# Will this change to a Trainium2 kernel pass its check?

The kernel runs 3 model parts in a row (beit, qwen317, starcoder3) on the 8 cores of one Trainium2 chip. It is written with Tile and Bass and kept as a source tree under src/, which a build step joins into one file. The check builds it, runs it in the instruction-level simulator with the race detector on, and compares the outputs with a reference. The source before the change passes.

## The change

~~~diff
--- a/src/beit/attention.py
+++ b/src/beit/attention.py
@@ -26,7 +26,7 @@
     return k.t.bp[:, u // 2 % 2, u % 2, :]
 def turn(k, n, u, e):
     k.nc.tensor.wait_ge(k.s.sp, u + 1)
-    flip(k, n, probs(k, u), 5)
+    flip(k, n, probs(k, u), range(5))
     (by_act if e else by_dve)(k, k.t.bpts[:, e, :], narrow16(k, n)[:, :640], (k.s.pn, n + 1), k.s.fn[n % 4])
 def mix(k, n, n0):
     nc, s, t = k.nc, k.s, k.t
--- a/src/beit/mlp.py
+++ b/src/beit/mlp.py
@@ -42,7 +42,7 @@
     nc.scalar.wait_ge(s.pn, n + 1)
     nc.scalar.activation(k.t.bhr[:, i % 2, :], narrow(k, n), AF.Gelu_apprx_tanh).then_inc(s.fn[n % 4], 1)
 def turn(k, at, i, made, copy=by_dve):
-    project.turn(k, at.n, k.t.bhr[:, i % 2, :], 4, k.t.bhidt[:, i % 2, :], (k.s.fn[made % 4], made // 4 + 1), copy)
+    project.turn(k, at.n, k.t.bhr[:, i % 2, :], range(4), k.t.bhidt[:, i % 2, :], (k.s.fn[made % 4], made // 4 + 1), copy)
     return at._replace(n=at.n + 1)
 def down(k, at, m, i, turned, sent, halves=(0, 1)):
     t = k.t
--- a/src/beit/qkv.py
+++ b/src/beit/qkv.py
@@ -72,7 +72,7 @@
 def turn_heads(k, m, n, made):
     nc, s, t = k.nc, k.s, k.t
     nc.tensor.wait_ge(s.fn[made % 4], made // 4 + 1)
-    flip(k, n, t.bqkv[:, m, :256], 2)
+    flip(k, n, t.bqkv[:, m, :256], range(2))
     nc.scalar.wait_ge(s.pn, n + 1)
     for e in range(2):
         rows = slice(64 * e, 64 * e + 64)
--- a/src/common/matmul.py
+++ b/src/common/matmul.py
@@ -9,12 +9,12 @@
 def accumulate_begin(k, out, left, right, n):
     for j in range(n):
         k.nc.tensor.matmul(out, left(j), right(j), start=j == 0, stop=False)
-def flip(k, n, rows, count):
+def flip(k, n, rows, blocks):
     nc, s = k.nc, k.s
     bank = narrow16(k, n)
     nc.tensor.wait_ge(s.fn[n % 4], n // 4)
-    for i in range(count):
-        last = nc.tensor.transpose(bank[:, i * 128:i * 128 + 128], rows[:, i * 128:i * 128 + 128], k.t.ident[:])
+    for i, b in enumerate(blocks):
+        last = nc.tensor.transpose(bank[:, i * 128:i * 128 + 128], rows[:, b * 128:b * 128 + 128], k.t.ident[:])
     last.then_inc(s.pn, 1)
 def fold(k, n, parts, chunks):
     nc, s = k.nc, k.s
--- a/src/common/project.py
+++ b/src/common/project.py
@@ -1,17 +1,22 @@
 from src.common.arena import narrow16, wide
 from src.common.evac import by_act, by_dve
-from src.common.matmul import accumulate, flip
-def turn(k, n, rows, count, out, ready, copy=by_dve):
+from src.common.matmul import accumulate, accumulate_begin, flip
+def turn(k, n, rows, blocks, out, ready, copy=by_dve):
     k.nc.tensor.wait_ge(*ready)
-    flip(k, n, rows, count)
-    copy(k, out, narrow16(k, n)[:, :128 * count], (k.s.pn, n + 1), k.s.fn[n % 4])
-def down(k, w, left, right, n, out, after=(), halves=(0, 1)):
+    flip(k, n, rows, blocks)
+    copy(k, out[:, 128 * blocks[0]:128 * blocks[-1] + 128], narrow16(k, n)[:, :128 * len(blocks)], (k.s.pn, n + 1), k.s.fn[n % 4])
+def down(k, w, left, right, n, out, after=(), halves=(0, 1), early=0, between=None):
     nc, s = k.nc, k.s
+    part = lambda h: slice(512 * h, 512 * h + 512)
+    if 0 in halves:
+        nc.tensor.wait_ge(s.fw[w % 2], 2 * (w // 2))
+    if early:
+        for h in halves:
+            accumulate_begin(k, wide(k, w)[:, part(h)], left, lambda c: right(c, part(h)), early)
+        between()
     for h in halves:
-        if h == 0:
-            nc.tensor.wait_ge(s.fw[w % 2], 2 * (w // 2))
-        cols = slice(512 * h, 512 * h + 512)
-        accumulate(k, wide(k, w)[:, cols], left, lambda c: right(c, cols), n).then_inc(s.pw, 1)
+        cols = part(h)
+        accumulate(k, wide(k, w)[:, cols], left, lambda c: right(c, cols), n, first=early).then_inc(s.pw, 1)
         for gate in after:
             (nc.scalar if h else nc.vector).wait_ge(*gate)
         (by_act if h else by_dve)(k, out[:, cols], wide(k, w)[:, cols], (s.pw, 2 * w + 1 + h), s.fw[w % 2])
--- a/src/common/rows.py
+++ b/src/common/rows.py
@@ -1,14 +1,15 @@
-from src.common.arena import narrow
+from src.common.arena import narrow16
 def rows(k, at, y, out, ready, copies):
     nc, s = k.nc, k.s
     _, t, c = y.shape
     nc.tensor.wait_ge(*ready)
-    for i in range(c // 4):
-        n, h, half = at.n + i, i // 2, i % 2
+    for h in range(c // 8):
+        n = at.n + h
         nc.tensor.wait_ge(s.fn[n % 4], n // 4)
         for j in range(8):
-            last = nc.tensor.matmul(narrow(k, n)[:t, j::8], y[:, :, h * 8 + j], k.t.ident[:, 64 * half:64 * half + 64], start=True, stop=True)
+            last = nc.tensor.transpose(narrow16(k, n)[:t, j * 128:j * 128 + 128], y[:, :, h * 8 + j], k.t.ident[:])
         last.then_inc(s.pn, 1)
-        copies[i % 2](k, out[:, i * 512:i * 512 + 512], narrow(k, n)[:t, :], (s.pn, n + 1), s.fn[n % 4])
-    return at._replace(n=at.n + c // 4)
+        copies[h % 2](k, out[:, h * 1024:h * 1024 + 1024].rearrange("t (p j) -> t p j", j=8),
+                      narrow16(k, n)[:t, :].rearrange("t (j p) -> t p j", j=8), (s.pn, n + 1), s.fn[n % 4])
+    return at._replace(n=at.n + c // 8)
 
--- a/src/common/stream.py
+++ b/src/common/stream.py
@@ -18,7 +18,8 @@
 def by_features(dst, w, h):
     rows = w.rearrange("(h p j) n -> h j p n", p=128, j=8)
     return [(dst[:, j, :], rows[h, j]) for j in range(8)]
-def by_rows(dst, w, block):
-    rows, cols = w.rearrange("(c p) n -> c p n", p=128), slice(1024 * block, 1024 * block + 1024)
-    return [(dst[:, c, cols], rows[c, :, cols]) for c in range(rows.shape[0])]
+def by_rows(dst, w, block, to=None):
+    part = lambda b: slice(1024 * b, 1024 * b + 1024)
+    rows = w.rearrange("(c p) n -> c p n", p=128)
+    return [(dst[:, c, part(block if to is None else to)], rows[c, :, part(block)]) for c in range(rows.shape[0])]
 
--- a/src/order/qwen.py
+++ b/src/order/qwen.py
@@ -53,38 +53,44 @@
     at = b_mlp.down(k, at, 2, 4, turned2, 33)
     return at, done, at.w - 1
 def mlp(k, at, attention_done, beit_down):
-    nc, s, t = k.nc, k.s, k.t
+    nc, s = k.nc, k.s
     nc.sync.wait_ge(*attention_done)
     stream.issue(k, qwen.loads(k, 4, (s.got[13], 16)))
     stream.issue(k, star.loads(k, 0, ()))
     stream.issue(k, star.loads(k, 1, ((s.got[15], 16),)))
+    step, turned = [at], []
+    def turn(m, made):
+        def stage():
+            turned.append(step[0].n)
+            step[0] = q_mlp.turn(k, step[0], m, made, 0)
+        return stage
     w = at.w
     for i in range(2):
         for h in range(2):
-            q_mlp.block(k, w + i, w, 0, i, h, 13)
+            q_mlp.block(k, w + i, w, 0, i, h, 13, turn(0, w + 1) if i and h else None)
             if (i, h) == (0, 0):
-                at = q_tok.enter_sum(k, at, 1, 11)
+                step[0] = q_tok.enter_sum(k, step[0], 1, 11)
             if (i, h) == (0, 1):
                 norm.table(k)
-                at = q_tok.enter_finish(k, at, 1, 14)
-    at = q_mlp.down(k, at._replace(w=w + 2), 0, w + 1, 10)
+                step[0] = q_tok.enter_finish(k, step[0], 1, 14)
+    at = q_mlp.down(k, step[0]._replace(w=w + 2), 0, w + 1, turned[0], 10)
     q_attn.send(k, 15, 0, (at.w - 2, at.w - 1))
     nc.gpsimd.wait_ge(s.got[15], 16)
     b_mlp.send(k, 12, REST, [beit_down])
     w = at.w
     for h in range(2):
         q_mlp.block(k, w, w, 1, 0, h, 14)
-    q_mlp.block(k, w + 1, w, 1, 1, 0, 14)
+    stream.issue(k, star.loads(k, 2, ((s.pw, 2 * w + 2),)), 5)
+    stream.issue(k, star.loads(k, 3, ((s.pw, 2 * w + 4),)), 5)
     norm.table(k)
     n = at.n
-    at = s_tok.arrive_sum(k, q_tok.leave(k, at, 0, 15), 0, n)
-    step = [at]
+    step[0] = s_tok.arrive_sum(k, q_tok.leave(k, at, 0, 15), 0, n)
     def center():
         step[0] = s_tok.arrive_center(k, step[0], 0)
-    q_mlp.block(k, w + 1, w, 1, 1, 1, 14, center)
-    at = s_tok.arrive_finish(k, step[0]._replace(w=w + 2), 0, 17)
-    stream.issue(k, star.loads(k, 2, ((s.pw, 2 * at.w), (s.got[17], 16))))
-    at = q_mlp.down(k, at, 1, w + 1, 11)
+    q_mlp.block(k, w + 1, w, 1, 1, 0, 14, center)
+    step[0] = s_tok.arrive_finish(k, step[0], 0, 17)
+    q_mlp.block(k, w + 1, w, 1, 1, 1, 14, turn(1, w + 1))
+    at = q_mlp.down(k, step[0]._replace(w=w + 2), 1, w + 1, turned[1], 11)
     nc.gpsimd.wait_ge(s.sent[12], 16)
     q_attn.send(k, 16, 1, (at.w - 2, at.w - 1))
     nc.gpsimd.wait_ge(s.pw, 2 * at.w)
--- a/src/order/star.py
+++ b/src/order/star.py
@@ -8,43 +8,57 @@
 from src.starcoder3 import mlp as s_mlp, tokens as s_tok
 def mlp(k, at):
     nc, s, t = k.nc, k.s, k.t
+    step, turned = [at], []
+    def turn(m, made):
+        def stage():
+            turned.append(step[0].n)
+            step[0] = s_mlp.turn(k, step[0], m, made, 0)
+        return stage
+    def rest(m, made, more=lambda at: at):
+        def stage():
+            n = step[0].n
+            step[0] = more(s_mlp.turn(k, step[0], m, made, 1))
+            nc.tensor.wait_ge(s.fn[n % 4], n // 4 + 1)
+        return stage
+    def arrive(at):
+        n = at.n
+        return s_tok.arrive_sum(k, q_tok.leave(k, at, 1, 16), 1, n)
     w = at.w
-    for h in range(2):
-        s_mlp.block(k, w, 0, h, 17)
-    turned = at.n
-    at = s_mlp.turn(k, at._replace(w=w + 1), 0, w)
+    s_mlp.block(k, w, 0, 0, 17)
+    s_mlp.block(k, w, 0, 1, 17, turn(0, w))
     norm.table(k)
-    n = at.n
-    at = s_tok.arrive_sum(k, q_tok.leave(k, at, 1, 16), 1, n)
-    y1_done = (s.fn[n % 4], n // 4 + 1)
     for eng in (nc.scalar, nc.vector):
         for x in (15, 16):
             eng.wait_ge(s.sent[x], 16)
     nc.gpsimd.wait_ge(s.credit[1], 16)
+    y1_done = (s.fn[(step[0].n + 1) % 4], (step[0].n + 1) // 4 + 1)
+    at = s_mlp.down(k, step[0]._replace(w=w + 1), 0, 0, turned[0], 21, between=rest(0, w, arrive))
+    at = step[0]._replace(w=at.w)
+    at = s_mlp.down(k, at, 0, 1, turned[0], 22, (0,))
     at = s_tok.arrive_center(k, at, 1)
-    at = s_mlp.down(k, at, 0, 0, turned, 21)
+    at = s_mlp.down(k, at, 0, 1, turned[0], 22, (1,))
+    at = s_mlp.down(k, at, 0, 2, turned[0], 23, (0,))
     at = s_tok.arrive_finish(k, at, 1, 18)
-    for i in (1, 2):
-        at = s_mlp.down(k, at, 0, i, turned, 21 + i)
+    at = s_mlp.down(k, at, 0, 2, turned[0], 23, (1,))
     at = b_mlp.leave(k, at, (12,), REST, 0)
     at = rows(k, at, t.by[:], t.brows[:], (s.nd, at.dve), (by_act, by_dve))
-    y0 = (at.n - 2, at.n - 1)
-    at = rows(k, at, t.qy[:], t.qrows[:32, :2048], y1_done, (by_act, by_dve))
-    for n in (at.n - 4, at.n - 3):
-        nc.scalar.wait_ge(s.fn[n % 4], n // 4 + 1)
+    at = rows(k, at, t.qy[:], t.qrows[:32, :2048], y1_done, (by_dve, by_act))
+    n = at.n - 2
+    nc.scalar.wait_ge(s.fn[n % 4], n // 4 + 1)
     nc.scalar.copy(t.qrows[:32, 2048:], t.qrows[:32, :1024]).then_inc(s.res2, 1)
-    for n in (*y0, *range(at.n - 4, at.n)):
+    for n in range(at.n - 3, at.n):
         nc.gpsimd.wait_ge(s.fn[n % 4], n // 4 + 1)
     first.send(k, [((), 19, first.rows_of(k.y[0]), t.brows[:]), ((), 20, first.rows_of(k.y[1]), t.qrows[:32, :2048])])
     w = at.w
-    for h in range(2):
-        s_mlp.block(k, w, 1, h, 18)
+    step[0] = at
+    s_mlp.block(k, w, 1, 0, 18)
+    s_mlp.block(k, w, 1, 1, 18, turn(1, w))
     landed(k, nc.tensor, "sbias")
     nc.tensor.wait_ge(s.res2, 1)
-    turned = at.n
-    at = s_mlp.turn(k, at._replace(w=w + 1), 1, w)
-    for i in range(3):
-        at = s_mlp.down(k, at, 1, i, turned, 24 + i)
+    at = s_mlp.down(k, step[0]._replace(w=w + 1), 1, 0, turned[1], 24, between=rest(1, w))
+    at = step[0]._replace(w=at.w)
+    for i in (1, 2):
+        at = s_mlp.down(k, at, 1, i, turned[1], 24 + i)
     pieces = []
     for m in range(2):
         for i in range(3):
--- a/src/qwen317/mlp.py
+++ b/src/qwen317/mlp.py
@@ -24,14 +24,22 @@
         nc.vector.wait_ge(s.fw[w_gate % 2], 2 * (w_gate // 2) + 2)
         nc.vector.wait_ge(s.pw, 2 * w + 1 + h)
         nc.vector.tensor_tensor(t.qhr[:, m, cols], t.qact[:, m, cols], bank, op=OP.mult).then_inc(s.fw[w % 2], 1)
-def down(k, at, m, made, sent):
-    nc, s, t, n = k.nc, k.s, k.t, at.n
-    project.turn(k, n, t.qhr[:, m, :], 6, t.qhidt[:, m, :], (s.fw[made % 2], 2 * (made // 2) + 2))
-    nc.tensor.wait_ge(s.fn[n % 4], n // 4 + 1)
+def turn(k, at, m, made, piece):
+    project.turn(k, at.n, k.t.qhr[:, m, :], (range(4), range(4, 6))[piece], k.t.qhidt[:, m, :], (k.s.fw[made % 2], 2 * (made // 2) + 1 + piece))
+    return at._replace(n=at.n + 1)
+def down(k, at, m, made, turned, sent):
+    nc, s, t = k.nc, k.s, k.t
+    step = [at]
+    def rest():
+        n = step[0].n
+        step[0] = turn(k, step[0], m, made, 1)
+        nc.tensor.wait_ge(s.fn[n % 4], n // 4 + 1)
+    nc.tensor.wait_ge(s.fn[turned % 4], turned // 4 + 1)
     for i in range(2):
         base = 1024 * i
         landed(k, nc.tensor, f"qdown{i}")
         project.down(k, at.w + i, lambda c: t.qhidt[:, m, c * 128:c * 128 + 128],
-                     lambda c, cols: t.qdown_w[:, c, base + cols.start:base + cols.stop], 6, part(k, m)[:, base:base + 1024], ((s.sent[sent], 16),))
-    return at._replace(n=n + 1, w=at.w + 2)
+                     lambda c, cols: t.qdown_w[:, c, base + cols.start:base + cols.stop], 6, part(k, m)[:, base:base + 1024], ((s.sent[sent], 16),),
+                     early=4 * (i == 0), between=rest)
+    return step[0]._replace(w=at.w + 2)
 
--- a/src/qwen317/qkv.py
+++ b/src/qwen317/qkv.py
@@ -38,7 +38,7 @@
 def turn(k, at, m):
     n = at.n
     k.nc.tensor.wait_ge(k.s.rd, 3 * m + 3)
-    flip(k, n, k.t.qrot[:, m, :], 3)
+    flip(k, n, k.t.qrot[:, m, :], range(3))
     by_dve(k, k.t.qkt[:, :, m * 128:m * 128 + 128], narrow16(k, n)[:, :384].rearrange("p (h q) -> p h q", h=3), (k.s.pn, n + 1), k.s.fn[n % 4])
     return at._replace(n=n + 1)
 
--- a/src/starcoder3/mlp.py
+++ b/src/starcoder3/mlp.py
@@ -1,11 +1,11 @@
 from src.common import exchange, project
 from src.common.arena import wide
-from src.common.matmul import accumulate
+from src.common.matmul import accumulate, accumulate_begin
 from src.common.stream import landed
 from src.common.types import AF
 from src.starcoder3.config import CHUNKS
 from src.starcoder3.plan import up_weight
-def block(k, w, m, h, x):
+def block(k, w, m, h, x, between=None):
     nc, s, t = k.nc, k.s, k.t
     a, b = (0, 512, 768)[h:h + 2]
     bank, cols = wide(k, w)[:, a:b], slice(a, b)
@@ -13,21 +13,27 @@
         nc.tensor.wait_ge(s.got[x], 16)
         landed(k, nc.tensor, "sup0", "sup1")
         nc.tensor.wait_ge(s.fw[w % 2], 2 * (w // 2))
-    accumulate(k, bank, lambda j: (t.shall0, t.shall1)[m][:, :, j], lambda j: up_weight(k, j, cols), CHUNKS, t.srow[:, cols]).then_inc(s.pw, 1)
+    left, right, first = lambda j: (t.shall0, t.shall1)[m][:, :, j], lambda j: up_weight(k, j, cols), 0
+    if between is not None:
+        first = CHUNKS // 2
+        accumulate_begin(k, bank, left, right, first)
+        between()
+    accumulate(k, bank, left, right, CHUNKS, t.srow[:, cols], first).then_inc(s.pw, 1)
     nc.scalar.wait_ge(s.pw, 2 * w + 1 + h)
     nc.scalar.activation(t.shr[:, m, cols], bank, AF.Gelu_apprx_tanh).then_inc(s.fw[w % 2], 1)
-def turn(k, at, m, made):
-    project.turn(k, at.n, k.t.shr[:, m, :], 6, k.t.shidt[:, m, :], (k.s.fw[made % 2], 2 * (made // 2) + 2))
+def turn(k, at, m, made, piece):
+    project.turn(k, at.n, k.t.shr[:, m, :], (range(4), range(4, 6))[piece], k.t.shidt[:, m, :], (k.s.fw[made % 2], 2 * (made // 2) + 1 + piece))
     return at._replace(n=at.n + 1)
-def down(k, at, m, i, turned, x):
+def down(k, at, m, i, turned, x, halves=(0, 1), between=None):
     nc, s, t, w = k.nc, k.s, k.t, at.w
-    landed(k, nc.tensor, f"sdown{i}")
-    nc.tensor.wait_ge(s.fn[turned % 4], turned // 4 + 1)
-    base = 1024 * i
-    project.down(k, w, lambda c: t.shidt[:, m, c * 128:c * 128 + 128],
-                 lambda c, cols: t.sdown_w[:, c, base + cols.start:base + cols.stop], 6, t.spart[:, m, base:base + 1024])
-    nc.gpsimd.wait_ge(s.fw[w % 2], 2 * (w // 2) + 2)
-    piece = slice(1024 * i, 1024 * i + 1024)
-    exchange.scatter(k, x, t.sgot[:, m:m + 1, piece], t.spart[:, m:m + 1, piece])
-    return at._replace(w=w + 1)
+    weight, piece = getattr(t, f"sdown{i}_w"), slice(1024 * i, 1024 * i + 1024)
+    if 0 in halves:
+        landed(k, nc.tensor, f"sdown{i}")
+        nc.tensor.wait_ge(s.fn[turned % 4], turned // 4 + 1)
+    project.down(k, w, lambda c: t.shidt[:, m, c * 128:c * 128 + 128], lambda c, cols: weight[:, c, cols], 6,
+                 t.spart[:, m, piece], halves=halves, early=4 * (between is not None), between=between)
+    if 1 in halves:
+        nc.gpsimd.wait_ge(s.fw[w % 2], 2 * (w // 2) + 2)
+        exchange.scatter(k, x, t.sgot[:, m:m + 1, piece], t.spart[:, m:m + 1, piece])
+    return at._replace(w=w + (1 in halves))
 
--- a/src/starcoder3/plan.py
+++ b/src/starcoder3/plan.py
@@ -8,12 +8,13 @@
     *stack(17_664, 0, 9, ("pick", [33, 32], BF)),
     *stack(Q, 4, 7, ("sup0_w", [128, 16, 768], BF)),
     *stack(arena.BEIT_W + 12_288, 5, 7, ("sup1_w", [128, 8, 768], BF)),
-    *stack(Q + 24_576, 6, 7, ("sdown_w", [128, 6, 3072], BF)),
+    *stack(Q + 24_576, 6, 7, *((f"sdown{i}_w", [128, 6, 1024], BF) for i in range(3))),
     *stack(A + 10_240, 5, 6, ("shall0", [128, 128, 24], BF)),
     *stack(A + 24_576, 5, 7, ("shall1", [128, 128, 24], BF)),
     *stack(A + 37_376, 5, 7, ("sx", [128, 32, 24], F32), ("shs", [128, 32, 24], BF)),
     *stack(Q + 86_016, 6, 7, ("shr", [128, 2, 768], BF)),
-    *stack(A, 7, 7, ("spart", [128, 2, 3072], BF), ("shidt", [128, 2, 768], BF)),
+    *stack(A, 7, 7, ("spart", [128, 2, 3072], BF)),
+    *stack(Q + 61_440, 6, 7, ("shidt", [128, 2, 768], BF)),
     *stack(A + 42_752, 7, 7, ("srows", [16, 6, 1024], BF)),
     *stack(Q + 73_728, 7, 7, ("sgot", [128, 2, 3072], BF)),
     *stack(arena.BEIT_W, 7, 7, *((f"sout{i}", [128, 1024], BF) for i in range(6))),
@@ -29,8 +30,8 @@
         yield "sup1", by_features(t.sup1_w, up, 2), None
         yield "sbias", [(t.qrows[32:33, :], k.ins["starcoder3_b_down"][:].unsqueeze(0))], None
     else:
-        for i in range(3):
-            yield f"sdown{i}", by_rows(t.sdown_w, k.ins["starcoder3_w_down"], i), None
+        for i in ((0, 1), (2,))[part - 2]:
+            yield f"sdown{i}", by_rows(getattr(t, f"sdown{i}_w"), k.ins["starcoder3_w_down"], i, 0), None
 def up_weight(k, j, cols):
     return k.t.sup0_w[:, j, cols] if j < 16 else k.t.sup1_w[:, j - 16, cols]
 
~~~

## Review

The diff moves StarCoder down weights into three tiles, splits the turns, and reworks rows with transposes. What does src/order/star.py hold before the change?

~~~text
$ cat -n src/order/star.py | sed -n '1,80p'
1	from src.beit import mlp as b_mlp
2	from src.beit.config import REST
3	from src.common import first, norm
4	from src.common.evac import by_act, by_dve
5	from src.common.rows import rows
6	from src.common.stream import landed
7	from src.qwen317 import tokens as q_tok
8	from src.starcoder3 import mlp as s_mlp, tokens as s_tok
9	def mlp(k, at):
10	    nc, s, t = k.nc, k.s, k.t
11	    w = at.w
12	    for h in range(2):
13	        s_mlp.block(k, w, 0, h, 17)
14	    turned = at.n
15	    at = s_mlp.turn(k, at._replace(w=w + 1), 0, w)
16	    norm.table(k)
17	    n = at.n
18	    at = s_tok.arrive_sum(k, q_tok.leave(k, at, 1, 16), 1, n)
19	    y1_done = (s.fn[n % 4], n // 4 + 1)
20	    for eng in (nc.scalar, nc.vector):
21	        for x in (15, 16):
22	            eng.wait_ge(s.sent[x], 16)
23	    nc.gpsimd.wait_ge(s.credit[1], 16)
24	    at = s_tok.arrive_center(k, at, 1)
25	    at = s_mlp.down(k, at, 0, 0, turned, 21)
26	    at = s_tok.arrive_finish(k, at, 1, 18)
27	    for i in (1, 2):
28	        at = s_mlp.down(k, at, 0, i, turned, 21 + i)
29	    at = b_mlp.leave(k, at, (12,), REST, 0)
30	    at = rows(k, at, t.by[:], t.brows[:], (s.nd, at.dve), (by_act, by_dve))
31	    y0 = (at.n - 2, at.n - 1)
32	    at = rows(k, at, t.qy[:], t.qrows[:32, :2048], y1_done, (by_act, by_dve))
33	    for n in (at.n - 4, at.n - 3):
34	        nc.scalar.wait_ge(s.fn[n % 4], n // 4 + 1)
35	    nc.scalar.copy(t.qrows[:32, 2048:], t.qrows[:32, :1024]).then_inc(s.res2, 1)
36	    for n in (*y0, *range(at.n - 4, at.n)):
37	        nc.gpsimd.wait_ge(s.fn[n % 4], n // 4 + 1)
38	    first.send(k, [((), 19, first.rows_of(k.y[0]), t.brows[:]), ((), 20, first.rows_of(k.y[1]), t.qrows[:32, :2048])])
39	    w = at.w
40	    for h in range(2):
41	        s_mlp.block(k, w, 1, h, 18)
42	    landed(k, nc.tensor, "sbias")
43	    nc.tensor.wait_ge(s.res2, 1)
44	    turned = at.n
45	    at = s_mlp.turn(k, at._replace(w=w + 1), 1, w)
46	    for i in range(3):
47	        at = s_mlp.down(k, at, 1, i, turned, 24 + i)
48	    pieces = []
49	    for m in range(2):
50	        for i in range(3):
51	            at, piece = s_tok.leave(k, at, m, i, 21 + 3 * m + i, 27 + 3 * m + i)
52	            pieces.append(piece)
53	    first.send(k, pieces)
~~~

star.py lines 9 to 53 showed one turn call after each pair of block calls, then the down calls in order. What are the placements of the moved StarCoder tiles before the change?

~~~text
$ cat -n src/starcoder3/plan.py | sed -n '1,60p'
1	from src.common import arena
2	from src.common.arena import stack
3	from src.common.stream import by_features, by_rows
4	from src.common.types import BF, F32
5	A, Q = arena.ACTS, arena.QWEN_W
6	ROWS = [
7	    *stack(14_848, 0, 9, ("srow", [1, 768], BF)),
8	    *stack(17_664, 0, 9, ("pick", [33, 32], BF)),
9	    *stack(Q, 4, 7, ("sup0_w", [128, 16, 768], BF)),
10	    *stack(arena.BEIT_W + 12_288, 5, 7, ("sup1_w", [128, 8, 768], BF)),
11	    *stack(Q + 24_576, 6, 7, ("sdown_w", [128, 6, 3072], BF)),
12	    *stack(A + 10_240, 5, 6, ("shall0", [128, 128, 24], BF)),
13	    *stack(A + 24_576, 5, 7, ("shall1", [128, 128, 24], BF)),
14	    *stack(A + 37_376, 5, 7, ("sx", [128, 32, 24], F32), ("shs", [128, 32, 24], BF)),
15	    *stack(Q + 86_016, 6, 7, ("shr", [128, 2, 768], BF)),
16	    *stack(A, 7, 7, ("spart", [128, 2, 3072], BF), ("shidt", [128, 2, 768], BF)),
17	    *stack(A + 42_752, 7, 7, ("srows", [16, 6, 1024], BF)),
18	    *stack(Q + 73_728, 7, 7, ("sgot", [128, 2, 3072], BF)),
19	    *stack(arena.BEIT_W, 7, 7, *((f"sout{i}", [128, 1024], BF) for i in range(6))),
20	]
21	UNDER_OUT = ("qact", "qhr", "qhidt", "bqkv_w", "bo_w", "bup_w", "bdown_w", "sup1_w")
22	def loads(k, part, gates):
23	    up, t = k.ins["starcoder3_w_up"], k.t
24	    for gate in gates:
25	        k.nc.sync.wait_ge(*gate)
26	    if part == 0:
27	        yield "sup0", [d for h in range(2) for d in by_features(t.sup0_w[:, 8 * h:8 * h + 8, :], up, h)], None
28	    elif part == 1:
29	        yield "sup1", by_features(t.sup1_w, up, 2), None
30	        yield "sbias", [(t.qrows[32:33, :], k.ins["starcoder3_b_down"][:].unsqueeze(0))], None
31	    else:
32	        for i in range(3):
33	            yield f"sdown{i}", by_rows(t.sdown_w, k.ins["starcoder3_w_down"], i), None
34	def up_weight(k, j, cols):
35	    return k.t.sup0_w[:, j, cols] if j < 16 else k.t.sup1_w[:, j - 16, cols]
~~~

How does the arena place tiles, and what are the banks?

~~~text
$ cat -n src/common/arena.py | sed -n '1,70p'
1	from types import SimpleNamespace
2	from src.common.types import BF, F32
3	SBUF = 212_640
4	FIXED, BEIT_W, ACTS, QWEN_W = 0, 18_432, 43_008, 113_664
5	def stack(offset, born, dies, *items):
6	    rows = []
7	    for name, shape, dtype in items:
8	        size = 4 if dtype is F32 else 2
9	        for d in shape[1:]:
10	            size *= d
11	        rows.append((name, shape, dtype, offset, -(-size // 32) * 32, born, dies))
12	        offset += -(-size // 32) * 32
13	    return rows
14	def check(rows):
15	    for i, (name, _, _, at, size, born, dies) in enumerate(rows):
16	        assert at + size <= SBUF, (name, at + size)
17	        for other, _, _, at2, size2, born2, dies2 in rows[:i]:
18	            assert name != other and (at + size <= at2 or at2 + size2 <= at or dies < born2 or dies2 < born), (name, other)
19	def place(nc, base, rows):
20	    check(rows)
21	    return SimpleNamespace(**{name: nc.alloc_sbuf_tensor_at(name, shape, dtype, offset=base + at) for name, shape, dtype, at, *_ in rows})
22	def wide(k, w):
23	    return k.psum[:, w % 2 * 1024:w % 2 * 1024 + 1024]
24	def narrow(k, n):
25	    b = 4 + n % 4
26	    return k.psum[:, b * 512:b * 512 + 512]
27	def narrow16(k, n):
28	    return narrow(k, n).bitcast(BF)
~~~

The arena check compares birth and death phases. The Qwen placements also matter for the new offsets. What do the Qwen tiles and loads show?

~~~text
$ cat -n src/qwen317/plan.py | sed -n '1,75p'
1	from src.common import arena
2	from src.common.arena import stack
3	from src.common.stream import by_features, by_rows
4	from src.common.types import BF, F32
5	VECTORS = ("qwen317_g_a", "qwen317_g_m", "starcoder3_g_m", "starcoder3_b_m")
6	STARTS = (0, 16, 32, 56, 80)
7	A = arena.ACTS
8	ROWS = [
9	    *stack(4_160, 0, 9, ("qvec", [128, 80], BF), ("qvecf", [128, 80], F32), ("qms", [128, 2, 3], F32), ("qy", [128, 32, 16], BF)),
10	    *stack(arena.QWEN_W, 0, 3, ("qqkv_w", [128, 16, 512], BF), ("qo_w", [128, 2, 2048], BF)),
11	    *stack(arena.QWEN_W + 24_576, 0, 5, ("qgu_w", [128, 2, 16, 768], BF)),
12	    *stack(arena.QWEN_W + 73_728, 4, 5, ("qdown_w", [128, 6, 2048], BF)),
13	    *stack(arena.QWEN_W + 73_728, 2, 3, ("qn", [128, 2, 3, 128], F32), ("qsw", [128, 2, 3, 128], F32), ("qrot", [128, 2, 384], BF),
14	           ("qjunk", [128, 2, 3, 128], BF), ("qv", [128, 2, 3, 128], F32), ("qkt", [128, 3, 256], BF), ("qval", [128, 2, 128], BF),
15	           ("qp", [128, 4, 256], BF), ("qpts", [128, 2, 512], BF), ("qmix", [128, 2, 256], BF)),
16	    *stack(arena.QWEN_W + 93_184, 0, 3, ("qgs", [128, 2, 2, 128], F32)),
17	    *stack(A + 62_720, 0, 3, ("qcg", [128, 2, 3, 128], F32), ("qsg", [128, 2, 3, 128], F32), ("qcs", [128, 2, 2, 64], BF), ("qg", [128, 2, 128], BF)),
18	    *stack(A + 62_720, 5, 9, ("qrows", [33, 3072], BF)),
19	    *stack(6_144, 2, 3, ("qz", [128, 256, 8], BF)),
20	    *stack(A + 42_752, 4, 5, ("qhall", [128, 256, 16], BF)),
21	    *stack(A + 50_944, 2, 5, ("qhs", [128, 32, 16], BF), ("qzs", [128, 32, 8], BF)),
22	    *stack(A + 52_480, 2, 6, ("qx", [128, 32, 16], F32)),
23	    *stack(A + 16_384, 3, 6, ("qgot", [128, 2, 2048], BF)),
24	    *stack(A + 30_720, 3, 6, ("qpart0", [128, 2048], BF)),
25	    *stack(A + 6_144, 3, 6, ("qpart1", [128, 2048], BF)),
26	    *stack(arena.BEIT_W, 5, 5, ("qact", [128, 2, 768], F32), ("qhr", [128, 2, 768], BF), ("qhidt", [128, 2, 768], BF)),
27	]
28	def loads(k, part, gate=None):
29	    ins, t = k.ins, k.t
30	    half = lambda i, n, h: by_features(t.qgu_w[:, i, 8 * h:8 * h + 8, :], ins[f"qwen317_w_{n}"], h)
31	    if part == 0:
32	        for n, a, b in (("q", 0, 256), ("k", 256, 384), ("v", 384, 512)):
33	            w = ins[f"qwen317_w_{n}"].rearrange("(h p j) n -> h p j n", p=128, j=8)
34	            yield f"qw{n}", [(t.qqkv_w[:, 8 * h:8 * h + 8, a:b], w[h]) for h in range(2)], gate
35	    elif part == 1:
36	        yield "qo_w", by_rows(t.qo_w, ins["qwen317_w_o"], 0) + by_rows(t.qo_w, ins["qwen317_w_o"], 1), gate
37	        yield "qwgate0", half(0, "gate", 0), gate
38	    elif part == 2:
39	        yield "qwgate1", half(0, "gate", 1), gate
40	    elif part == 3:
41	        for h in range(2):
42	            yield f"qwup{h}", half(1, "up", h), gate
43	    else:
44	        for i in range(2):
45	            yield f"qdown{i}", by_rows(t.qdown_w, ins["qwen317_w_down"], i), gate
46	def small(k, eng):
47	    ins, t, sem = k.ins, k.t, k.s.vec2
48	    for i, n in enumerate(("cos", "sin")):
49	        eng.dma_start(t.qcs[:, i], ins[f"qwen317_{n}"].rearrange("(m t) d -> t m d", t=128)).then_inc(sem, 16)
50	    for i, n in enumerate(("g_qn", "g_kn")):
51	        eng.dma_start(t.qg[:, i], ins[f"qwen317_{n}"][:].unsqueeze(0).to_broadcast([128, 128])).then_inc(sem, 16)
52	def vec(k, name):
53	    i = VECTORS.index(name)
54	    return k.t.qvecf[:, STARTS[i]:STARTS[i + 1]]
55	def part(k, m):
56	    return (k.t.qpart0, k.t.qpart1)[m]
~~~

sdown_w and the new shidt offset lie in the span of qgu_w, offset 24576 with 49152 bytes. The order of blocks and loads decides when qgu_w is free. What is the old order in src/order/qwen.py?

~~~text
$ cat -n src/order/qwen.py | sed -n '1,80p'
1	from src.beit import mlp as b_mlp
2	from src.beit.config import REST
3	from src.common import exchange, norm, stream
4	from src.common.warm import warm
5	from src.qwen317 import attention as q_attn, mlp as q_mlp, plan as qwen, qkv as q_qkv, tokens as q_tok
6	from src.starcoder3 import plan as star, tokens as s_tok
7	def attention(k, at, turned0, turned4):
8	    nc, s = k.nc, k.s
9	    u = at.soft
10	    at = q_qkv.product(k, at, 0, 8)
11	    at = q_qkv.rotate(k, at, 0)
12	    at = b_mlp.down(k, at, 0, 2, turned0, 2, (0,))
13	    b_mlp.table(k)
14	    one = at.n
15	    at = b_mlp.up(k, at, 1, 4)
16	    b_mlp.activate(k, 3, one, turned4)
17	    norm.table(k)
18	    n = at.n
19	    at = q_qkv.turn(k, at, 0)
20	    at = b_mlp.down(k, at, 0, 2, turned0, 2, (1,))
21	    at = q_attn.score(k, at, 0, n)
22	    at = q_qkv.product(k, at, 1, 9)
23	    n = at.n
24	    at = q_attn.turn(k, at, 0, u)
25	    turned1 = at.n
26	    at = b_mlp.turn(k, at, 3, one)
27	    at = q_attn.mix(k, at, 0, n)
28	    n = at.n - 1
29	    at = q_qkv.rotate(k, at, 1)
30	    for eng in (nc.scalar, nc.vector):
31	        for x in (5, 6):
32	            eng.wait_ge(s.sent[x], 16)
33	    at = q_attn.project(k, at, 0, n, 10)
34	    at = b_mlp.down(k, at, 1, 3, turned1, 2, (0,))
35	    n = at.n
36	    at = q_qkv.turn(k, at, 1)
37	    at = b_mlp.down(k, at, 1, 3, turned1, 2, (1,))
38	    at = q_attn.score(k, at, 1, n)
39	    b_mlp.table(k)
40	    two = at.n
41	    at = b_mlp.up(k, at, 2, 34)
42	    b_mlp.activate(k, 4, two, turned0)
43	    norm.table(k)
44	    n = at.n
45	    at = q_attn.turn(k, at, 1, u + 2)
46	    turned2 = at.n
47	    at = b_mlp.turn(k, at, 4, two)
48	    at = q_attn.mix(k, at, 1, n)
49	    n = at.n - 1
50	    at = q_tok.enter_sum(k, at, 0, 10)
51	    at = q_attn.project(k, at, 1, n, 11, lambda at: q_tok.enter_finish(k, at, 0, 13))
52	    done = (s.pw, 2 * at.w)
53	    at = b_mlp.down(k, at, 2, 4, turned2, 33)
54	    return at, done, at.w - 1
55	def mlp(k, at, attention_done, beit_down):
56	    nc, s, t = k.nc, k.s, k.t
57	    nc.sync.wait_ge(*attention_done)
58	    stream.issue(k, qwen.loads(k, 4, (s.got[13], 16)))
59	    stream.issue(k, star.loads(k, 0, ()))
60	    stream.issue(k, star.loads(k, 1, ((s.got[15], 16),)))
61	    w = at.w
62	    for i in range(2):
63	        for h in range(2):
64	            q_mlp.block(k, w + i, w, 0, i, h, 13)
65	            if (i, h) == (0, 0):
66	                at = q_tok.enter_sum(k, at, 1, 11)
67	            if (i, h) == (0, 1):
68	                norm.table(k)
69	                at = q_tok.enter_finish(k, at, 1, 14)
70	    at = q_mlp.down(k, at._replace(w=w + 2), 0, w + 1, 10)
71	    q_attn.send(k, 15, 0, (at.w - 2, at.w - 1))
72	    nc.gpsimd.wait_ge(s.got[15], 16)
73	    b_mlp.send(k, 12, REST, [beit_down])
74	    w = at.w
75	    for h in range(2):
76	        q_mlp.block(k, w, w, 1, 0, h, 14)
77	    q_mlp.block(k, w + 1, w, 1, 1, 0, 14)
78	    norm.table(k)
79	    n = at.n
80	    at = s_tok.arrive_sum(k, q_tok.leave(k, at, 0, 15), 0, n)
~~~

The Qwen block takes a between stage in the changed order. What does src/qwen317/mlp.py do with it?

~~~text
$ cat -n src/qwen317/mlp.py | sed -n '1,50p'
1	from src.common import project
2	from src.common.arena import wide
3	from src.common.matmul import accumulate, accumulate_begin
4	from src.common.stream import landed
5	from src.common.types import AF, OP
6	from src.qwen317.plan import part
7	def block(k, w, w_gate, m, i, h, x, between=None):
8	    nc, s, t = k.nc, k.s, k.t
9	    a, b = (0, 512, 768)[h:h + 2]
10	    bank, cols = wide(k, w)[:, a:b], slice(a, b)
11	    if h == 0:
12	        nc.tensor.wait_ge(s.got[x], 16)
13	        landed(k, nc.tensor, *(("qwgate0", "qwgate1"), ("qwup0", "qwup1"))[i])
14	        nc.tensor.wait_ge(s.fw[w % 2], 2 * (w // 2))
15	    left, right = lambda j: t.qhall[:, m * 128:m * 128 + 128, j], lambda j: t.qgu_w[:, i, j, cols]
16	    if between is not None:
17	        accumulate_begin(k, bank, left, right, 8)
18	        between()
19	    accumulate(k, bank, left, right, 16, first=8 * (between is not None)).then_inc(s.pw, 1)
20	    if i == 0:
21	        nc.scalar.wait_ge(s.pw, 2 * w + 1 + h)
22	        nc.scalar.activation(t.qact[:, m, cols], bank, AF.Silu).then_inc(s.fw[w % 2], 1)
23	    else:
24	        nc.vector.wait_ge(s.fw[w_gate % 2], 2 * (w_gate // 2) + 2)
25	        nc.vector.wait_ge(s.pw, 2 * w + 1 + h)
26	        nc.vector.tensor_tensor(t.qhr[:, m, cols], t.qact[:, m, cols], bank, op=OP.mult).then_inc(s.fw[w % 2], 1)
27	def down(k, at, m, made, sent):
28	    nc, s, t, n = k.nc, k.s, k.t, at.n
29	    project.turn(k, n, t.qhr[:, m, :], 6, t.qhidt[:, m, :], (s.fw[made % 2], 2 * (made // 2) + 2))
30	    nc.tensor.wait_ge(s.fn[n % 4], n // 4 + 1)
31	    for i in range(2):
32	        base = 1024 * i
33	        landed(k, nc.tensor, f"qdown{i}")
34	        project.down(k, at.w + i, lambda c: t.qhidt[:, m, c * 128:c * 128 + 128],
35	                     lambda c, cols: t.qdown_w[:, c, base + cols.start:base + cols.stop], 6, part(k, m)[:, base:base + 1024], ((s.sent[sent], 16),))
36	    return at._replace(n=n + 1, w=at.w + 2)
~~~

The early sums use accumulate_begin and accumulate with first. How do these treat start and stop flags?

~~~text
$ cat -n src/common/matmul.py | sed -n '1,60p'
1	from src.common.arena import narrow, narrow16
2	def accumulate(k, out, left, right, n, row=None, first=0):
3	    nc = k.nc
4	    for j in range(first, n):
5	        last = nc.tensor.matmul(out, left(j), right(j), start=j == 0, stop=j == n - 1 and row is None)
6	    if row is not None:
7	        last = nc.tensor.matmul(out, k.t.one[:], row, start=False, stop=True)
8	    return last
9	def accumulate_begin(k, out, left, right, n):
10	    for j in range(n):
11	        k.nc.tensor.matmul(out, left(j), right(j), start=j == 0, stop=False)
12	def flip(k, n, rows, count):
13	    nc, s = k.nc, k.s
14	    bank = narrow16(k, n)
15	    nc.tensor.wait_ge(s.fn[n % 4], n // 4)
16	    for i in range(count):
17	        last = nc.tensor.transpose(bank[:, i * 128:i * 128 + 128], rows[:, i * 128:i * 128 + 128], k.t.ident[:])
18	    last.then_inc(s.pn, 1)
19	def fold(k, n, parts, chunks):
20	    nc, s = k.nc, k.s
21	    sums = narrow(k, n)[:, :16 * len(parts) * chunks].rearrange("p (t c) -> p t c", c=chunks)
22	    nc.tensor.wait_ge(s.fn[n % 4], n // 4)
23	    for i, part in enumerate(parts):
24	        for c in range(chunks):
25	            h, j = divmod(c, 8)
26	            last = nc.tensor.matmul(sums[:, 16 * i:16 * i + 16, c], part[:, h * 1024 + j:h * 1024 + 1024:8], k.t.sel[:], start=True, stop=True)
27	    last.then_inc(s.pn, 1)
28	    return sums
~~~

The issue call takes a third argument of 5 in the changed order. What does stream.py do with it and with landed?

~~~text
$ cat -n src/common/stream.py | sed -n '1,50p'
1	from src.common.sems import LOADS
2	def issue(k, loads, depth=LOADS):
3	    nc, ring = k.nc, k.s.ld
4	    for name, dmas, gate in loads:
5	        if gate is not None:
6	            nc.sync.wait_ge(*gate)
7	        for dst, src in dmas:
8	            i = k.dmas
9	            if i >= depth:
10	                nc.sync.wait_ge(ring[(i - depth) % LOADS], 16 * ((i - depth) // LOADS + 1))
11	            nc.sync.dma_start(dst, src).then_inc(ring[i % LOADS], 16)
12	            k.dmas = i + 1
13	        k.load[name] = (k.dmas - min(len(dmas), LOADS), k.dmas)
14	def landed(k, eng, *names):
15	    for name in names:
16	        for i in range(*k.load[name]):
17	            eng.wait_ge(k.s.ld[i % LOADS], 16 * (i // LOADS + 1))
18	def by_features(dst, w, h):
19	    rows = w.rearrange("(h p j) n -> h j p n", p=128, j=8)
20	    return [(dst[:, j, :], rows[h, j]) for j in range(8)]
21	def by_rows(dst, w, block):
22	    rows, cols = w.rearrange("(c p) n -> c p n", p=128), slice(1024 * block, 1024 * block + 1024)
23	    return [(dst[:, c, cols], rows[c, :, cols]) for c in range(rows.shape[0])]
~~~

Line 10 of issue waits for the DMA depth places back while the ring has LOADS semaphores. Hazard A: depth 5 may leave the reused ring semaphore unordered. Other hazards: early weight loads over qgu_w, shidt over qgu_w, engine order around arrive. What are LOADS and the other depths?

~~~text
$ grep -rnE 'LOADS|issue\(|depth|\.dmas|\.load\b' src
src/common/stream.py:1:from src.common.sems import LOADS
src/common/stream.py:2:def issue(k, loads, depth=LOADS):
src/common/stream.py:8:            i = k.dmas
src/common/stream.py:9:            if i >= depth:
src/common/stream.py:10:                nc.sync.wait_ge(ring[(i - depth) % LOADS], 16 * ((i - depth) // LOADS + 1))
src/common/stream.py:11:            nc.sync.dma_start(dst, src).then_inc(ring[i % LOADS], 16)
src/common/stream.py:12:            k.dmas = i + 1
src/common/stream.py:13:        k.load[name] = (k.dmas - min(len(dmas), LOADS), k.dmas)
src/common/stream.py:16:        for i in range(*k.load[name]):
src/common/stream.py:17:            eng.wait_ge(k.s.ld[i % LOADS], 16 * (i // LOADS + 1))
src/common/sems.py:2:LOADS = 10
src/common/sems.py:10:        ld=many("ld", LOADS),
src/order/qwen.py:58:    stream.issue(k, qwen.loads(k, 4, (s.got[13], 16)))
src/order/qwen.py:59:    stream.issue(k, star.loads(k, 0, ()))
src/order/qwen.py:60:    stream.issue(k, star.loads(k, 1, ((s.got[15], 16),)))
src/order/qwen.py:86:    stream.issue(k, star.loads(k, 2, ((s.pw, 2 * at.w), (s.got[17], 16))))
src/order/start.py:7:    stream.issue(k, beit.loads(k, 0))
src/order/start.py:8:    vectors.load(k, nc.scalar, s.vec, t.bvec, [f"beit_{n}" for n in beit.VECTORS[:2]])
src/order/start.py:16:    vectors.load(k, nc.gpsimd, s.vec2, t.bvec[:, 16:], [f"beit_{n}" for n in beit.VECTORS[2:]])
src/order/start.py:18:    vectors.load(k, nc.gpsimd, s.vec2, t.qvec, qwen.VECTORS)
src/order/start.py:22:    stream.issue(k, beit.loads(k, 1))
src/order/start.py:23:    stream.issue(k, qwen.loads(k, 0))
src/order/start.py:24:    stream.issue(k, beit.mlp_loads(k))
src/order/start.py:25:    stream.issue(k, qwen.loads(k, 1), 4)
src/order/start.py:26:    stream.issue(k, qwen.loads(k, 2, (s.got[33], 16)), 5)
src/order/start.py:27:    stream.issue(k, qwen.loads(k, 3, (s.got[9], 16)), 6)
~~~

LOADS is 10 and start.py line 25 also drops from depth 10 to 4 and leaves older loads unwaited, but that closes nothing alone. The tail of the Qwen order was cut at line 80. What do lines 80 on show about the credit and the last loads?

~~~text
$ cat -n src/order/qwen.py | sed -n '80,110p'
80	    at = s_tok.arrive_sum(k, q_tok.leave(k, at, 0, 15), 0, n)
81	    step = [at]
82	    def center():
83	        step[0] = s_tok.arrive_center(k, step[0], 0)
84	    q_mlp.block(k, w + 1, w, 1, 1, 1, 14, center)
85	    at = s_tok.arrive_finish(k, step[0]._replace(w=w + 2), 0, 17)
86	    stream.issue(k, star.loads(k, 2, ((s.pw, 2 * at.w), (s.got[17], 16))))
87	    at = q_mlp.down(k, at, 1, w + 1, 11)
88	    nc.gpsimd.wait_ge(s.sent[12], 16)
89	    q_attn.send(k, 16, 1, (at.w - 2, at.w - 1))
90	    nc.gpsimd.wait_ge(s.pw, 2 * at.w)
91	    exchange.grant(k, 1)
92	    return at
~~~

q_tok.leave stands inside the new stage. Which engines and waits do the Qwen token functions hold?

~~~text
$ cat -n src/qwen317/tokens.py | sed -n '1,75p'
1	from src.beit import mlp as b_mlp
2	from src.beit.config import LAST
3	from src.common import exchange, norm
4	from src.common.matmul import fold
5	from src.common.types import OP
6	from src.qwen317.config import EPS, WIDTH
7	from src.qwen317.plan import vec
8	def depart(k, at, m, x_in, place):
9	    at = b_mlp.leave(k, at, (x_in,), (LAST[m],), place)
10	    return norm.rms_sum(k, at, output(k, m), place)
11	def output(k, m):
12	    return k.t.by[:, 16 * LAST[m]:16 * LAST[m] + 16, :]
13	def arrive(k, at, m, x, place):
14	    nc, s, t = k.nc, k.s, k.t
15	    own, y = slice(16 * m, 16 * m + 16), output(k, m)
16	    at = norm.rms_finish(k, at, y, None, WIDTH // 2, EPS, t.qzs[:, own, :], place)
17	    nc.gpsimd.wait_ge(s.nd, at.dve)
18	    exchange.gather(k, x, spread(t.qz[:])[:, m:m + 1], t.qzs[:, own, :].rearrange("p (m t) c -> p m (t c)", t=16))
19	    nc.vector.tensor_copy(t.qx[:, own, :].rearrange("p t (h j) -> p t h j", h=2), y.unsqueeze(2).to_broadcast([128, 16, 2, 8])).then_inc(s.nd, 1)
20	    return at._replace(dve=at.dve + 1)
21	def enter_sum(k, at, m, x):
22	    nc, s, t, n = k.nc, k.s, k.t, at.n
23	    own = slice(16 * m, 16 * m + 16)
24	    nc.tensor.wait_ge(s.got[x], 16)
25	    sums = fold(k, n, [t.qgot[:, m, :]], 16)
26	    nc.vector.wait_ge(s.nd, at.dve)
27	    nc.vector.wait_ge(s.pn, n + 1)
28	    nc.vector.tensor_tensor(t.qx[:, own, :], t.qx[:, own, :], sums, op=OP.add).then_inc(s.fn[n % 4], 1)
29	    nc.vector.wait_ge(s.fn[n % 4], n // 4 + 1)
30	    return norm.rms_sum(k, at._replace(n=n + 1), t.qx[:, own, :], own.start)
31	def enter_finish(k, at, m, x):
32	    nc, s, t = k.nc, k.s, k.t
33	    own = slice(16 * m, 16 * m + 16)
34	    at = norm.rms_finish(k, at, t.qx[:, own, :], vec(k, "qwen317_g_m"), WIDTH, EPS, t.qhs[:, own, :], own.start)
35	    nc.gpsimd.wait_ge(s.nd, at.dve)
36	    exchange.gather(k, x, spread(t.qhall[:])[:, m:m + 1], t.qhs[:, own, :].rearrange("p (m t) c -> p m (t c)", t=16))
37	    return at
38	def leave(k, at, m, x_in):
39	    nc, s, t, n = k.nc, k.s, k.t, at.n
40	    own = slice(16 * m, 16 * m + 16)
41	    nc.tensor.wait_ge(s.got[x_in], 16)
42	    sums = fold(k, n, [t.qgot[:, m, :]], 16)
43	    nc.vector.wait_ge(s.pn, n + 1)
44	    nc.vector.tensor_tensor(t.qy[:, own, :], t.qx[:, own, :], sums, op=OP.add).then_inc(s.fn[n % 4], 1)
45	    nc.vector.wait_ge(s.fn[n % 4], n // 4 + 1)
46	    return at._replace(n=n + 1)
47	def spread(hall):
48	    return hall.rearrange("p (m r t) c -> p m r (t c)", r=8, t=16)
~~~

The transpose in rows.py now takes the whole ident tile. Where is ident placed and where are transposes emitted in src/?

~~~text
$ grep -rnE 'ident|transpose\(|TRN|race|"ones"' src
src/qwen317/attention.py:17:        nc.tensor.matmul(bank[:, m * 128:wd], t.ident[:], t.mask[:], start=False, stop=True).then_inc(s.pn, 1)
src/qwen317/attention.py:31:            last = nc.tensor.transpose(bank[:, i:i + 128], t.qp[:, 2 * m + e, r * 128:r * 128 + 128], t.ident[:])
src/common/warm.py:6:        nc.tensor.matmul(narrow(k, n), k.t.ident[:], k.t.zeros[:], start=True, stop=True)
src/common/rows.py:10:            last = nc.tensor.matmul(narrow(k, n)[:t, j::8], y[:, :, h * 8 + j], k.t.ident[:, 64 * half:64 * half + 64], start=True, stop=True)
src/common/consts.py:4:    0, 0, 9, ("ident", [128, 128], BF), ("flip", [128, 128], BF), ("mask", [128, 128], BF), ("sel", [128, 16], BF),
src/common/consts.py:5:    ("ones", [128, 128], F32), ("one", [1, 128], BF), ("eps", [128, 2], F32),
src/common/consts.py:10:        (t.ident, 1.0, [[-1, 128]], 0, OP.is_equal, 0.0),
src/common/consts.py:29:        nc.vector.tensor_copy(t.pick[:32, :], t.ident[:32, :32])
src/common/consts.py:30:        nc.vector.tensor_reduce(t.sel[:], t.ident[:].rearrange("k (r p) -> k p r", p=16), axis=AX.X, op=OP.add).then_inc(s.cd, 1)
src/common/matmul.py:17:        last = nc.tensor.transpose(bank[:, i * 128:i * 128 + 128], rows[:, i * 128:i * 128 + 128], k.t.ident[:])
src/beit/ln.py:30:        last = nc.tensor.transpose(bank[:, j * 128:j * 128 + 128], t.bxn[:, m % 2, j::8], t.ident[:])
src/beit/residual.py:14:            last = nc.tensor.matmul(bank[:, :, j], t.bxr[:, j::8], t.ident[:80, a:b], start=True, stop=True)
~~~

ident is BF, 128 by 128, placed in consts.py line 4. No rule of the detector for hazard A was found. Does the check accept the changed kernel?

## Verdict

1. The change splits hidden-layer turns, starts down sums early, moves norm stages, splits sdown_w, moves shidt and uses transposes in rows.
2. Memory: sdown0 and sdown1 cover Q+24576 to Q+49152, the first half of qgu_w; load 2 waits for pw 2w+2, the end of its last readers. sdown2 lies in the second half behind pw 2w+4. shidt at Q+61440 follows sdown2, ends before sgot at Q+73728, and no longer overlaps shall0, which the split block still reads.
3. Partial waits: thresholds 2*(made//2)+1 count a half made by one engine, scalar in StarCoder and vector in Qwen. The remaining blocks wait for +2, then for the copy through fn.
4. PSUM: the halves of a wide tile are separate banks, start is set at chunk 0, turns use banks 4 to 7.
5. Order: the leave in the new stage waits on earlier emitted work; credit[1] is granted in qwen.py lines 90 to 91, before star waits. y1_done names the bank after the remaining turn, which is leave's.
6. rows: eight bf16 blocks of 128 fill a bank; the index mapping is unchanged, the send waits for all three new banks, and the scalar copy into qrows for the bank of the columns it reads.
7. Weightiest: at the drop to depth 5 on a ring of 10, the issue loop has not waited for the DMAs 6 to 10 back. start.py line 25 drops likewise from 10 to 4 and passes, yet the detector's rule was not read. Open, weighed as likely harmless.

Forecast: passes.

## The check

~~~text
tile_stack_beit_qwen317_starcoder3.py: 40 modules, 1462 lines
Relative error of output 0 in the simulator: 3.404e-03
Relative error of output 1 in the simulator: 4.942e-03
Relative error of output 2 in the simulator: 5.508e-03
1 passed
~~~

## What the pass rests on

The check passed with errors of 3.404e-03, 4.942e-03 and 5.508e-03, so hazard A did not fire in this run. Safety rests on shidt lying outside shall0 while the early turn writes it. What does the check report with shidt back at its old offset?

The new offset of shidt, Q + 61_440, keeps the early turn away from shall0, which lies at A + 10_240 with 6144 bytes. The turn now runs halfway through the second half of StarCoder block 0, whose later matmuls still read shall0. At the old offset, A + 12_288, the vector copy of the turn writes into shall0, and the tensor engine waits for that copy only in down. The late matmuls should then read overwritten bytes or race with the copy. The arena check should not object, since the old row had phase 7 alone.

~~~diff
--- a/src/starcoder3/plan.py
+++ b/src/starcoder3/plan.py
@@ -14,7 +14,7 @@
     *stack(A + 37_376, 5, 7, ("sx", [128, 32, 24], F32), ("shs", [128, 32, 24], BF)),
     *stack(Q + 86_016, 6, 7, ("shr", [128, 2, 768], BF)),
     *stack(A, 7, 7, ("spart", [128, 2, 3072], BF)),
-    *stack(Q + 61_440, 6, 7, ("shidt", [128, 2, 768], BF)),
+    *stack(A + 12_288, 7, 7, ("shidt", [128, 2, 768], BF)),
     *stack(A + 42_752, 7, 7, ("srows", [16, 6, 1024], BF)),
     *stack(Q + 73_728, 7, 7, ("sgot", [128, 2, 3072], BF)),
     *stack(arena.BEIT_W, 7, 7, *((f"sout{i}", [128, 1024], BF) for i in range(6))),
~~~

The kernel should build and then fail, most likely with a race between the vector engine's copy into shidt and the tensor engine's reads of shall0; a report of potentially conflicting bytes is the second possibility.

~~~text
tile_stack_beit_qwen317_starcoder3.py: 40 modules, 1462 lines
E   concourse.bass_interp.WorkerRaceCondition: Worker process crashed during simulation: 1 (exit code 1), 2 (exit code 1), 3 (exit code 1), 4 (exit code 1), 5 (exit code 1), 6 (exit code 1), 7 (exit code 1), 8 (exit code 1)
E   Worker 1 raised bass_rust.RaceCondition: Single-core race (core 0)
E   WRITE(timed_kernel/shidt_193) without proper synchronization with prior op READ(timed_kernel/shall0_187) which is PE instruction #815, but this WRITE is only synchronized with PE instructions through #814.
E   Prior Instruction I-2565 :  PE Matmult out=[dt.float32@psum_set+1536:[[4096, 128], [1, 256]]] in=[dt.bfloat16@timed_kernel/sup0_w_182_set+9728:[[12288, 128], [1, 256]], dt.bfloat16@timed_kernel/shall0_187_set+12:[[3072, 128], [24, 128]]] start_tensor_calc=False stop_tensor_calc=False tile_size=(128, 128) tile_position=(0, 0)  layer=timed_kernel
E   Current Instruction I-2564 : DVE TensorCopy wait:S[pn]>=93 out=[dt.bfloat16@timed_kernel/shidt_193_set:[[1536, 128], [1, 512]]] in=[dt.bfloat16@psum_set+4096:[[8192, 128], [1, 512]]]  update:S[fn0]++1 layer=timed_kernel
E   Prior READ AP: PhysicalAccessPattern(ap=[[3072, 128], [24, 128]], offset=12, dtype=dt.bfloat16, dynamic_ap_info=None, memref='timed_kernel/shall0_187', memsetref='timed_kernel/shall0_187_set', shape_register=None, bass_ap=None)
E   Current WRITE AP: PhysicalAccessPattern(ap=[[1536, 128], [1, 512]], offset=0, dtype=dt.bfloat16, dynamic_ap_info=None, memref='timed_kernel/shidt_193', memsetref='timed_kernel/shidt_193_set', shape_register=None, bass_ap=None)
E   Shadow view of prior READ:1311
E   Shadow view of current WRITE:1346
E   Prior Instruction Traceback:
E     File "test_sim_stack_beit_qwen317_starcoder3.py", line 1161, in test_tile_stack_beit_qwen317_starcoder3
E       _rtest()
E     File "test_sim_stack_beit_qwen317_starcoder3.py", line 867, in test_tile_stack_beit_qwen317_starcoder3
E       _ret = tile_stack_beit_qwen317_starcoder3_kernel(tc, ins, outs)
E     File "src/main.py:14, in tile_stack_beit_qwen317_starcoder3_kernel
E       schedule__run(tc, ins, outs)
E     File "src/schedule.py:25, in schedule__run
E       order_star__mlp(k, at)
E     File "src/order/star.py:28, in order_star__mlp
E       starcoder3_mlp__block(k, w, 0, 1, 17, turn(0, w))
E     File "src/starcoder3/mlp.py:21, in starcoder3_mlp__block
E       common_matmul__accumulate(k, bank, left, right, starcoder3_config__CHUNKS, t.srow[:, cols], first).then_inc(s.pw, 1)
E     File "src/common/matmul.py:5, in common_matmul__accumulate
E       last = nc.tensor.matmul(out, left(j), right(j), start=j == 0, stop=j == n - 1 and row is None)
E   Current Instruction Traceback:
E     File "test_sim_stack_beit_qwen317_starcoder3.py", line 1161, in test_tile_stack_beit_qwen317_starcoder3
E       _rtest()
E     File "test_sim_stack_beit_qwen317_starcoder3.py", line 867, in test_tile_stack_beit_qwen317_starcoder3
E       _ret = tile_stack_beit_qwen317_starcoder3_kernel(tc, ins, outs)
E     File "src/main.py:14, in tile_stack_beit_qwen317_starcoder3_kernel
E       schedule__run(tc, ins, outs)
E     File "src/schedule.py:25, in schedule__run
E       order_star__mlp(k, at)
E     File "src/order/star.py:28, in order_star__mlp
E       starcoder3_mlp__block(k, w, 0, 1, 17, turn(0, w))
E     File "src/starcoder3/mlp.py:20, in starcoder3_mlp__block
E       between()
E     File "src/order/star.py:15, in stage
E       step[0] = starcoder3_mlp__turn(k, step[0], m, made, 0)
E     File "src/starcoder3/mlp.py:25, in starcoder3_mlp__turn
...
E     File "src/common/evac.py:6, in common_evac__by_dve
E       k.nc.vector.tensor_copy(out, bank).then_inc(free, 1)
E   caused by RuntimeError: in instruction I-2564: OpDebugInfo(OpDebugInfoData { op_name: None, tensorizer_id: None, filename: Some("tile_stack_beit_qwen317_starcoder3.py"), lineno: Some(215), bass_funcname: Some("common_evac__by_dve"), kernel_name: Some("test_tile_stack_beit_qwen317_starcoder3:timed_kernel"), 
E   (The other workers' errors are in this exception's `raised`, and on stderr.)
1 failed
~~~

## Why

In the changed kernel, src/starcoder3/mlp.py calls the turn inside StarCoder block 0, second half, before the remaining matmuls that read shall0. The turn's vector copy into shidt waits on pn for the transposes, which precede those matmuls. src/starcoder3/plan.py moves shidt to Q + 61_440, clear of shall0. With shidt alone put back at A + 12_288, the run ended in RaceCondition: the copy was ordered through PE instruction 814, while instruction 815 still read shall0. That isolates the placement; neither run isolates the load gates on pw, the ring depth of 5 or the split waits on fw. In these versions, shidt over shall0's bytes held when the copy waited for transposes issued after shall0's last matmul, failed when matmuls remained, and the early copy held with shidt elsewhere.

Read before the verdict: src/order/star.py:1-80, src/starcoder3/plan.py:1-60, src/common/arena.py:1-70, src/qwen317/plan.py:1-75, src/order/qwen.py:1-80, src/qwen317/mlp.py:1-50, src/common/matmul.py:1-60, src/common/stream.py:1-50, src/order/qwen.py:80-110, src/qwen317/tokens.py:1-75.
